# Will this change to a Trainium2 kernel pass its check?

The kernel runs 3 model parts in a row (vith, stable3, phimoe) on the 8 cores of one Trainium2 chip. It is written with Tile and Bass and kept as a source tree under src/, which a build step joins into one file. The check builds it, runs it in the instruction-level simulator with the race detector on, and compares the outputs with a reference. The source before the change passes.

## The change

~~~diff
--- a/src/phimoe/experts.py
+++ b/src/phimoe/experts.py
@@ -51,7 +51,7 @@
     yield out
 def output(cx, hid, t, give, part, first):
     nc, jobs = cx.nc, []
-    rows = cx.arena.tile("p_rows")
+    rows = [cx.arena.tile(f"p_rows{i}") for i in range(2)]
     for i, (a, b) in enumerate(spans(C.WIDTH, 1024)):
         ps = cx.bank("sc", [P, 2 * 512], F32)
         def fill(ps=ps, a=a, b=b):
@@ -62,16 +62,16 @@
                         w = t["down"][k, 2 * C.FULL if f == C.FULL else x * C.FULL + f, a + c : a + d]
                         ins = nc.tensor.matmul(ps[half, c:d], hid[k, f, half], w, start=f == 0, stop=f == C.FULL)
             return ins
-        jobs.append(Job(ps, fill, "dve" if i else "act", copy(rows[:, a:b], ps[:]), [rows]))
+        jobs.append(Job(ps, fill, "dve" if i else "act", copy(rows[i][:], ps[:]), [rows[i]]))
     cx.pipe.run(jobs, [hid, t["down"]])
     yield
     for i in range(2):
         if first:
-            wide_rows(cx, [give[:, i, :]], lambda k, a, b: rows[:, a:b], C.WIDTH, lambda a, b: (part, part[:, i, a:b]), 0, [give, rows])
+            wide_rows(cx, [give[:, i, :]], lambda k, a, b: rows[a // 1024][:, a % 1024 : (b - 1) % 1024 + 1], C.WIDTH, lambda a, b: (part, part[:, i, a:b]), 0, [give, *rows])
         else:
             for a, b in spans(C.WIDTH, 512):
                 ps = cx.bank("mm", [P, 512], F32)
-                nc.tensor.matmul(ps[:], give[:, i, :], rows[:, a:b], start=True, stop=True)
+                nc.tensor.matmul(ps[:], give[:, i, :], rows[a // 1024][:, a % 1024 : a % 1024 + 512], start=True, stop=True)
                 nc.vector.tensor_tensor(out=part[:, i, a:b], in0=ps[:], in1=part[:, i, a:b], op=ALU.add)
         yield
 def one_pass(cx, p, route, x, t, part):
--- a/src/phimoe/plan.py
+++ b/src/phimoe/plan.py
@@ -11,7 +11,8 @@
     "p_act": ((P, 448), F32, 12, 12),
     "p_hid": ((P, 448), BF16, 12, 12),
     "p_hidT": ((P, 4, P), BF16, 12, 12),
-    "p_rows": ((P, 2048), BF16, 12, 12),
+    "p_rows0": ((P, 1024), BF16, 12, 12),
+    "p_rows1": ((P, 1024), BF16, 12, 12),
     "p_part": ((P, 2, 2048), BF16, 12, 13),
     "p_got": ((P, 8, 512), BF16, 10, 14),
     "p_y": ((P, 512), BF16, 13, 14),
--- a/src/schedule.py
+++ b/src/schedule.py
@@ -19,7 +19,7 @@
 from src.vith.plan import PLAN as V_PLAN
 from src.vith.stages import Vith
 LIMIT = 163000
-SEED = 3899
+SEED = 33581
 DRAMS = {f"y0{p}": (2 * P, V.WIDTH) for p in V.PAIRS} | {f"y1{g}": (2 * P, S.WIDTH) for g in S.GROUPS} | {"y2": (2 * P, M.WIDTH)}
 def program(tc, ins, outs):
     cx = Context(tc, ins, outs)
@@ -67,7 +67,7 @@
     run(c)
     load(m.expert_loads(1), r["s_gotA"])
     r.open("p_x")
-    weave(s.qkv("B"), {3: [lambda: s.residual("B"), experts_norm(s, m)], 6: [lambda: v.out("C")]})
+    weave(s.qkv("B"), {3: [lambda: s.residual("B")], 4: [experts_norm(s, m)], 6: [lambda: v.out("C")]})
     r.open("p_got", "s_gotB", "s_gottB", *DRAMS)
     load(m.down_loads(), r["p_x"])
     weave(s.attention("B"), {0: [m.route.load_count]})
~~~

## Review

The diff splits p_rows into two tiles, changes SEED, and moves experts_norm from slot 3 to slot 4 of the weave in src/schedule.py. What do the lines around that weave show about the order of residual and experts_norm, and where SEED goes?

~~~text
$ cat -n src/schedule.py | sed -n '1,80p'
1	import concourse.bass as bass
2	from src.common.arena import Arena
3	from src.common.base import P, ROWS
4	from src.common.context import Context
5	from src.common.matmul import warm
6	from src.common.order import run, some, weave
7	from src.common.outputs import store
8	from src.common.pipe import Pipe
9	from src.common.rounds import Rounds
10	from src.common.rows import Blocks
11	from src.common.stream import Stream
12	from src.phimoe import config as M
13	from src.phimoe.plan import PLAN as P_PLAN
14	from src.phimoe.stages import Phimoe
15	from src.stable3 import config as S
16	from src.stable3.plan import PLAN as S_PLAN
17	from src.stable3.stages import Stable3
18	from src.vith import config as V
19	from src.vith.plan import PLAN as V_PLAN
20	from src.vith.stages import Vith
21	LIMIT = 163000
22	SEED = 3899
23	DRAMS = {f"y0{p}": (2 * P, V.WIDTH) for p in V.PAIRS} | {f"y1{g}": (2 * P, S.WIDTH) for g in S.GROUPS} | {"y2": (2 * P, M.WIDTH)}
24	def program(tc, ins, outs):
25	    cx = Context(tc, ins, outs)
26	    cx.arena = Arena(cx, V_PLAN | S_PLAN | P_PLAN, LIMIT, SEED)
27	    cx.stream, cx.pipe, cx.rounds = Stream(cx), Pipe(cx, "pipe"), Rounds(cx, DRAMS)
28	    with tc.manual_schedule():
29	        order(cx)
30	    cx.close()
31	def start(cx, v, s, m):
32	    first, rest = v.loads()
33	    cx.stream.load(first + m.gate_loads() + rest + s.loads())
34	    cx.pid = cx.nc.sync.partition_id()
35	    cx.pid_rows = bass.ds(cx.pid * ROWS, ROWS)
36	    v.own_rows()
37	    cx.rounds.open("v_gotoA", "v_gotoB", "v_hTA", "v_hTB", "v_hTC", "v_gotmA")
38	    cx.blocks = {g: Blocks(cx, V.BLOCKS, n, V.PAIR_ROWS, f"v_{g}") for g, n in V.ROWS_OF.items()}
39	    cx.blocks["out"] = Blocks(cx, S.BLOCKS, P // S.BLOCKS, ROWS, "s")
40	    steps = v.qkv()
41	    warm(cx, 20)
42	    finish = [lambda b=b: b.finish(cx) for b in cx.blocks.values()]
43	    weave(steps, {2: [m.routes()], 6: finish[:1], 7: finish[1:2], 8: [finish[2], *v.vectors()]})
44	def order(cx):
45	    v, s, m = Vith(cx), Stable3(cx), Phimoe(cx)
46	    load, r = cx.stream.load, cx.rounds
47	    start(cx, v, s, m)
48	    weave(v.attention(), {1: [s.prepare], 3: [lambda: load(s.low_loads(), r["v_gotoA"])], 4: [v.rows("A")]})
49	    run(s.bias_row())
50	    fold = s.fold()
51	    weave(v.mlp("A"), {1: [v.rows("B")], 4: [some(fold, 3)]})
52	    r.open("s_xA", "v_gotmB", "s_xB")
53	    loads = m.loads()
54	    load(loads + m.expert_loads(0), r["v_gotmA"])
55	    picks = s.picks()
56	    weave(v.mlp("B"), {-1: [fold, fold], 1: [some(picks, 1)], 4: [s.hand_over("A", lambda: v.out("A") or v.y["A"])]})
57	    c = v.mlp("C")
58	    weave(some(c, 5), {-1: [picks], 0: [m.vectors]})
59	    run(fold, picks)
60	    s.heads()
61	    load(s.out_loads())
62	    weave(s.qkv("A"), {2: [s.hand_over("B", lambda: v.out("B") or v.y["B"])]})
63	    r.open("s_gotA", "s_gottA")
64	    weave(s.attention("A"), {0: [lambda: s.residual("A"), some(c, 1)], 2: [some(c, 1)]})
65	    run(s.share("A"))
66	    r.open("v_gotmC")
67	    run(c)
68	    load(m.expert_loads(1), r["s_gotA"])
69	    r.open("p_x")
70	    weave(s.qkv("B"), {3: [lambda: s.residual("B"), experts_norm(s, m)], 6: [lambda: v.out("C")]})
71	    r.open("p_got", "s_gotB", "s_gottB", *DRAMS)
72	    load(m.down_loads(), r["p_x"])
73	    weave(s.attention("B"), {0: [m.route.load_count]})
74	    r.now.to_root(v.sends() + s.sends("A"))
75	    run(s.share("B"))
76	    store(cx, v.stores() + s.stores("A"))
77	    run(m.experts())
78	    s.out("B")
79	    r.now.to_root(s.sends("B"))
80	    m.out()
~~~

The lines show Arena(cx, plans, LIMIT, SEED) on line 26 and weave from src.common.order on line 6; slot 4 is inside s.qkv("B"), whose step count is not shown. How does src/common/arena.py use the plan spans and SEED to place tiles?

~~~text
$ cat -n src/common/arena.py | sed -n '1,60p'
1	import random
2	from src.common.base import BF16, F32
3	GRAIN = 32
4	def bytes_of(shape, dtype):
5	    n = 4 if dtype == F32 else 2
6	    for d in shape[1:]:
7	        n *= d
8	    return -(-n // GRAIN) * GRAIN
9	def _first_fit(plan, order):
10	    at = {}
11	    for name in order:
12	        shape, dtype, first, last = plan[name]
13	        size = bytes_of(shape, dtype)
14	        taken = sorted((at[m], at[m] + bytes_of(*plan[m][:2])) for m in at if plan[m][2] <= last and first <= plan[m][3])
15	        pos = 0
16	        for a, b in taken:
17	            if pos + size <= a:
18	                break
19	            pos = max(pos, b)
20	        at[name] = pos
21	    return at, max(at[n] + bytes_of(*plan[n][:2]) for n in at)
22	def place(plan, limit, seeds):
23	    size = {n: bytes_of(*plan[n][:2]) for n in plan}
24	    best = 0
25	    for seed in seeds:
26	        rng = random.Random(seed)
27	        noise = {n: size[n] * (plan[n][3] - plan[n][2] + 1) ** (0, 0.3, 1)[seed % 3] * (1 + rng.uniform(-0.6, 0.6)) for n in plan}
28	        at, top = _first_fit(plan, sorted(plan, key=lambda n: (-noise[n], plan[n][2], n)))
29	        if top <= limit:
30	            return at
31	        best = min(best or top, top)
32	    need = max((sum(size[n] for n in plan if plan[n][2] <= ph <= plan[n][3]), ph) for ph in range(20))
33	    raise AssertionError(f"arena: {best} bytes, limit {limit}; {need[0]} are live in phase {need[1]}")
34	class Arena:
35	    def __init__(self, cx, plan, limit, seed):
36	        self.plan, self.at = plan, place(plan, limit, range(seed, seed + 300))
37	        self.top = max(self.at[n] + bytes_of(*plan[n][:2]) for n in plan)
38	        self.pool = cx.pool("arena", 1)
39	    def tile(self, name):
40	        shape, dtype, _, _ = self.plan[name]
41	        return self.pool.tile(list(shape), dtype, name=name, offset=self.at[name])
42	class Banks:
43	    PLAN = {"tp": (0, 1), "mm": (2, 3), "sc": (4, 6)}
44	    def __init__(self, cx):
45	        self.pool, self.turn = cx.psum("banks", 1), dict.fromkeys(self.PLAN, 0)
46	        self.size = cx.nc.PSUM_BANK_SIZE_BYTES
47	    def __call__(self, kind, shape, dtype):
48	        banks = self.PLAN[kind]
49	        at = banks[self.turn[kind] % len(banks)]
50	        self.turn[kind] += 1
51	        return self.pool.tile(shape, dtype, name=kind, offset=at * self.size)
~~~

arena.py lines 9 to 31 place tiles by first fit over phase spans, trying 300 seeds from SEED, and raise on line 33 if none fits; offsets may change for every tile. src/schedule.py imports weave from src.common.order: how does weave run slots 3 and 4, and what happens to a slot that is not reached?

~~~text
$ cat -n src/common/order.py | sed -n '1,40p'
1	def pipeline(n, *stages):
2	    for step in range(n + max(lag for lag, _ in stages)):
3	        for lag, f in stages:
4	            if 0 <= step - lag < n:
5	                f(step - lag)
6	        yield step
7	def weave(main, fillers=()):
8	    live, fillers = [], dict(fillers)
9	    def fill(step):
10	        for f in fillers.get(step, ()):
11	            if hasattr(f, "__next__"):
12	                live.append(f)
13	            else:
14	                f()
15	        for g in live[::-1]:
16	            if next(g, live) is live:
17	                live.remove(g)
18	    fill(-1)
19	    for step, _ in enumerate(main):
20	        fill(step)
21	    run(*live)
22	def run(*gens):
23	    for g in gens:
24	        for _ in g:
25	            pass
26	def chain(*gens):
27	    for g in gens:
28	        yield from g
29	def some(gen, n):
30	    for _ in range(n):
31	        if next(gen, gen) is gen:
32	            return
33	        yield
~~~

order.py lines 7 to 21 advance live fillers once per main step and drain them on line 21, so a slot that main never reaches is skipped silently. The diff moves experts_norm and splits p_rows: where in src/ are these, the phimoe tiles p_x and p_part, and s.qkv defined and used?

~~~text
$ grep -rnE 'experts_norm|def qkv|def residual|p_rows|"p_part|"p_x|"p_got|"p_hid|def wide_rows|def copy|class Job|def experts|expert_loads|down_loads|def load_count' src
src/stable3/stages.py:38:    def qkv(self, g):
src/stable3/stages.py:48:    def residual(self, g):
src/stable3/rows.py:9:def residual(cx, group, y0, picks):
src/schedule.py:54:    load(loads + m.expert_loads(0), r["v_gotmA"])
src/schedule.py:68:    load(m.expert_loads(1), r["s_gotA"])
src/schedule.py:69:    r.open("p_x")
src/schedule.py:70:    weave(s.qkv("B"), {3: [lambda: s.residual("B"), experts_norm(s, m)], 6: [lambda: v.out("C")]})
src/schedule.py:71:    r.open("p_got", "s_gotB", "s_gottB", *DRAMS)
src/schedule.py:72:    load(m.down_loads(), r["p_x"])
src/schedule.py:85:def experts_norm(s, m):
src/common/pipe.py:24:def copy(out, in_):
src/common/matmul.py:7:def wide_rows(cx, lhs, rhs, width, put, turn, reads):
src/vith/stages.py:15:    def qkv(self):
src/phimoe/stages.py:16:    def expert_loads(self, x):
src/phimoe/stages.py:17:        return weights.expert_loads(self.cx, self.t, x)
src/phimoe/stages.py:18:    def down_loads(self):
src/phimoe/stages.py:19:        return weights.down_loads(self.cx, self.t)
src/phimoe/stages.py:27:        buf, n = cx.rounds["p_x"], C.BLOCKS * ROWS
src/phimoe/stages.py:29:        cx.rounds.now.gather("p_x", moves, "R (b j) c -> S (R j) b c", alone=True, j=ROWS)
src/phimoe/stages.py:31:    def experts(self):
src/phimoe/stages.py:32:        cx, part = self.cx, self.cx.arena.tile("p_part")
src/phimoe/stages.py:33:        yield from experts.steps(cx, self.route, cx.rounds["p_x"], self.t, part)
src/phimoe/stages.py:34:        cx.rounds.now.deal("p_got", part[:], cx.blocks["out"], C.BLOCK)
src/phimoe/stages.py:36:        self.y = rows.layer_out(self.cx, self.cx.rounds["p_got"], self.x)
src/phimoe/experts.py:26:    act, hid = cx.arena.tile("p_act"), cx.arena.tile("p_hid")
src/phimoe/experts.py:43:    out = cx.arena.tile("p_hidT")
src/phimoe/experts.py:54:    rows = cx.arena.tile("p_rows")
src/phimoe/route.py:40:    def load_count(self):
src/phimoe/plan.py:8:    "p_x": ((P, 2, 2048), BF16, 9, 12),
src/phimoe/plan.py:12:    "p_hid": ((P, 448), BF16, 12, 12),
src/phimoe/plan.py:13:    "p_hidT": ((P, 4, P), BF16, 12, 12),
src/phimoe/plan.py:14:    "p_rows": ((P, 2048), BF16, 12, 12),
src/phimoe/plan.py:15:    "p_part": ((P, 2, 2048), BF16, 12, 13),
src/phimoe/plan.py:16:    "p_got": ((P, 8, 512), BF16, 10, 14),
src/phimoe/weights.py:13:def expert_loads(cx, t, x):
src/phimoe/weights.py:19:def down_loads(cx, t):
~~~

The grep put the p_rows tile at src/phimoe/experts.py line 54 as its only allocation, copy in src/common/pipe.py, wide_rows in src/common/matmul.py. The hunk uses Job with a reads or writes list [rows[i]]: how does src/common/pipe.py run jobs, and what does that last list do?

~~~text
$ cat -n src/common/pipe.py | sed -n '1,60p'
1	from collections import namedtuple
2	Job = namedtuple("Job", "bank fill who empty tiles")
3	class Pipe:
4	    def __init__(self, cx, name):
5	        self.cx, self.name = cx, name
6	        self.pe, self.act, self.dve = (cx.tc.alloc_semaphore(f"{name}_{x}") for x in ("pe", "act", "dve"))
7	    def run(self, jobs, reads):
8	        nc, engines = self.cx.nc, {"act": (self.cx.nc.scalar, self.act), "dve": (self.cx.nc.vector, self.dve)}
9	        count, emptied = dict.fromkeys(engines, 0), {}
10	        done = {(self.pe, len(jobs)): list(reads)}
11	        with self.cx.tc.tile_critical(name=self.name, done=done):
12	            for i, job in enumerate(jobs):
13	                if id(job.bank) in emptied:
14	                    nc.tensor.wait_ge(*emptied[id(job.bank)])
15	                job.fill().then_inc(self.pe, 1)
16	                engine, sem = engines[job.who]
17	                engine.wait_ge(self.pe, i + 1)
18	                job.empty(engine).then_inc(sem, 1)
19	                count[job.who] += 1
20	                emptied[id(job.bank)] = sem, count[job.who]
21	                done.setdefault((sem, count[job.who]), []).extend([job.bank, *job.tiles])
22	    def after(self, engine, who, n):
23	        engine.wait_ge(self.act if who == "act" else self.dve, n)
24	def copy(out, in_):
25	    return lambda engine: (engine.copy if hasattr(engine, "activation") else engine.tensor_copy)(out=out, in_=in_)
~~~

The same grep put wide_rows at src/common/matmul.py line 7; the hunk now passes it rows[a // 1024] with a slice ending at (b - 1) % 1024 + 1 and [give, *rows]. Which chunk widths does wide_rows use, and what does it do with reads?

~~~text
$ cat -n src/common/matmul.py | sed -n '1,50p'
1	from src.common.base import F32, P, spans
2	from src.common.pipe import Job, copy
3	def accumulate(cx, out, lhs, rhs):
4	    for k, x in enumerate(lhs):
5	        ins = cx.nc.tensor.matmul(out, x, rhs(k), start=k == 0, stop=k == len(lhs) - 1)
6	    return ins
7	def wide_rows(cx, lhs, rhs, width, put, turn, reads):
8	    jobs, banks = [], {}
9	    for i, (a, b) in enumerate(spans(width, 1024)):
10	        kind, n = ("sc", i % 2) if b - a > 512 else ("mm", 0)
11	        if (kind, n) not in banks:
12	            banks[kind, n] = cx.bank(kind, [P, 1024 if kind == "sc" else 512], F32)
13	        bank, (tile, out) = banks[kind, n], put(a, b)
14	        def fill(bank=bank, a=a, b=b):
15	            for c, d in spans(b - a):
16	                ins = accumulate(cx, bank[:, c:d], lhs, lambda k: rhs(k, a + c, a + d))
17	            return ins
18	        jobs.append(Job(bank, fill, "dve" if (i + turn) % 2 else "act", copy(out, bank[:, : b - a]), [tile]))
19	    cx.pipe.run(jobs, reads)
20	def warm(cx, n, columns=512):
21	    ps = cx.bank("tp", [P, 512], F32)
22	    for _ in range(n):
23	        cx.nc.tensor.matmul(ps[:, :columns], cx.c.ident[:], cx.c.filler[:, :columns], start=True, stop=True)
~~~

The grep showed rows allocated on line 54 of src/phimoe/experts.py, inside output, which the hunk rewrites. Does any other generator there read rows?

~~~text
$ cat -n src/phimoe/experts.py | sed -n '1,80p'
1	from src.common.base import ACT, ALU, BF16, F32, P, spans
2	from src.common.matmul import wide_rows
3	from src.common.order import run
4	from src.common.pipe import Job, copy
5	from src.phimoe import config as C
6	HALVES = [slice(x * C.SIDE, (x + 1) * C.SIDE) for x in range(C.EXPERTS)]
7	def gathered(cx, x, pick, t):
8	    nc = cx.nc
9	    h = [cx.arena.tile(f"p_picked{i}") for i in range(2)]
10	    for part in range(2):
11	        ps = cx.bank("sc", [P, 8, P], F32)
12	        for k in range(8):
13	            block = slice((part * 8 + k) * P, (part * 8 + k + 1) * P)
14	            for i in range(2):
15	                nc.tensor.matmul(ps[:, k, :], x[:, i, block], pick[:, i].rearrange("p x s -> p (x s)"), start=i == 0, stop=i == 1)
16	        for k in range(8):
17	            at = slice(part * 8 + k, part * 8 + k + 1)
18	            src, g, b = ps[:, k, :], t["g_m"][:, at], t["b_m"][:, at]
19	            if part == 0 and k >= 4:
20	                nc.scalar.activation(h[part][:, k, :], src, ACT.Identity, bias=b, scale=g)
21	            else:
22	                nc.vector.tensor_scalar(out=h[part][:, k, :], in0=src, scalar1=g, scalar2=b, op0=ALU.mult, op1=ALU.add)
23	        yield h
24	def hidden(cx, h, t):
25	    nc, jobs = cx.nc, []
26	    act, hid = cx.arena.tile("p_act"), cx.arena.tile("p_hid")
27	    for n in ("gate", "up"):
28	        ps = cx.bank("mm", [P, 512], F32)
29	        def fill(n=n, ps=ps):
30	            for k in range(C.NK):
31	                for x, half in enumerate(HALVES):
32	                    ins = nc.tensor.matmul(ps[half, : C.HIDDEN], h[k // 8][:, k % 8, half], t[n, x][:, k, :], start=k == 0, stop=k == C.NK - 1)
33	            return ins
34	        def empty(engine, n=n, ps=ps):
35	            if n == "gate":
36	                return engine.activation(act[:], ps[:, : C.HIDDEN], ACT.Silu)
37	            cx.pipe.after(engine, "act", 1)
38	            return engine.tensor_tensor(out=hid[:], in0=ps[:, : C.HIDDEN], in1=act[:], op=ALU.mult)
39	        jobs.append(Job(ps, fill, "act" if n == "gate" else "dve", empty, [act] if n == "gate" else [act, hid]))
40	    cx.pipe.run(jobs, [*h, *(t[n, x] for n in ("gate", "up") for x in range(C.EXPERTS))])
41	    yield
42	    ps = cx.bank("tp", [P, 8, P], BF16)
43	    out = cx.arena.tile("p_hidT")
44	    for f in range(C.FULL):
45	        nc.tensor.transpose(out=ps[:, f, :], in_=hid[:, f * P : (f + 1) * P], identity=cx.c.ident[:])
46	    for half in HALVES:
47	        nc.tensor.transpose(out=ps[half, C.FULL, half], in_=hid[half, C.FULL * P :], identity=cx.c.ident[half, half])
48	    nc.vector.tensor_copy(out=out[:, : C.FULL, :], in_=ps[:, : C.FULL, :])
49	    for half in HALVES:
50	        nc.vector.tensor_copy(out=out[half, C.FULL, half], in_=ps[half, C.FULL, half])
51	    yield out
52	def output(cx, hid, t, give, part, first):
53	    nc, jobs = cx.nc, []
54	    rows = cx.arena.tile("p_rows")
55	    for i, (a, b) in enumerate(spans(C.WIDTH, 1024)):
56	        ps = cx.bank("sc", [P, 2 * 512], F32)
57	        def fill(ps=ps, a=a, b=b):
58	            for c, d in spans(b - a):
59	                for f in range(C.FULL + 1):
60	                    for x, half in enumerate(HALVES):
61	                        k = half if f == C.FULL else slice(0, P)
62	                        w = t["down"][k, 2 * C.FULL if f == C.FULL else x * C.FULL + f, a + c : a + d]
63	                        ins = nc.tensor.matmul(ps[half, c:d], hid[k, f, half], w, start=f == 0, stop=f == C.FULL)
64	            return ins
65	        jobs.append(Job(ps, fill, "dve" if i else "act", copy(rows[:, a:b], ps[:]), [rows]))
66	    cx.pipe.run(jobs, [hid, t["down"]])
67	    yield
68	    for i in range(2):
69	        if first:
70	            wide_rows(cx, [give[:, i, :]], lambda k, a, b: rows[:, a:b], C.WIDTH, lambda a, b: (part, part[:, i, a:b]), 0, [give, rows])
71	        else:
72	            for a, b in spans(C.WIDTH, 512):
73	                ps = cx.bank("mm", [P, 512], F32)
74	                nc.tensor.matmul(ps[:], give[:, i, :], rows[:, a:b], start=True, stop=True)
75	                nc.vector.tensor_tensor(out=part[:, i, a:b], in0=ps[:], in1=part[:, i, a:b], op=ALU.add)
76	        yield
77	def one_pass(cx, p, route, x, t, part):
78	    if p:
79	        run(route.matrices(p))
80	    pick, give = route.tables
~~~

pipe.py lines 10 to 21 list each job's tiles under its engine's count; matmul.py lines 15 to 16 pass absolute a + c to the new rhs; experts.py line 54 is the sole p_rows. Open hazards: placement, critical-section waits for rows[i], and the delayed experts_norm against v.out("C") at 6. What does experts_norm hold?

~~~text
$ cat -n src/schedule.py | sed -n '78,110p'
78	    s.out("B")
79	    r.now.to_root(s.sends("B"))
80	    m.out()
81	    r.now.to_root(m.sends())
82	    store(cx, s.stores("B"))
83	    store(cx, m.stores())
84	    r.close()
85	def experts_norm(s, m):
86	    s.out("A")
87	    yield from m.hand_over(s.y["A"][0])
~~~

Lines 85 to 87 of src/schedule.py run s.out("A") on the first advance of the generator, then yield from m.hand_over; its step count is not there. The earlier grep put the p_x gather at line 29 of src/phimoe/stages.py. In which step does that gather occur, and what does hand_over hold across yields?

~~~text
$ cat -n src/phimoe/stages.py | sed -n '1,50p'
1	from src.common.base import ROWS
2	from src.common.outputs import sends
3	from src.phimoe import config as C, experts, route, rows, weights
4	class Phimoe:
5	    def __init__(self, cx):
6	        self.cx = cx
7	    def gate_loads(self):
8	        self.gates, loads = weights.gate_loads(self.cx)
9	        return loads
10	    def routes(self):
11	        self.route = route.Route(self.cx, self.gates)
12	        return self.route.steps()
13	    def loads(self):
14	        self.t, loads = weights.loads(self.cx)
15	        return loads
16	    def expert_loads(self, x):
17	        return weights.expert_loads(self.cx, self.t, x)
18	    def down_loads(self):
19	        return weights.down_loads(self.cx, self.t)
20	    def vectors(self):
21	        for n in ("g_m", "b_m"):
22	            self.t[n].finish(self.cx)
23	    def hand_over(self, x):
24	        self.x, cx, blocks = x, self.cx, self.cx.blocks["out"]
25	        for h in rows.norm(cx, x, blocks):
26	            yield
27	        buf, n = cx.rounds["p_x"], C.BLOCKS * ROWS
28	        moves = [(buf[:, t, :].rearrange("p (b c) -> p b c", b=C.BLOCKS), h[t * n : (t + 1) * n, : C.BLOCK]) for t in range(2)]
29	        cx.rounds.now.gather("p_x", moves, "R (b j) c -> S (R j) b c", alone=True, j=ROWS)
30	        yield
31	    def experts(self):
32	        cx, part = self.cx, self.cx.arena.tile("p_part")
33	        yield from experts.steps(cx, self.route, cx.rounds["p_x"], self.t, part)
34	        cx.rounds.now.deal("p_got", part[:], cx.blocks["out"], C.BLOCK)
35	    def out(self):
36	        self.y = rows.layer_out(self.cx, self.cx.rounds["p_got"], self.x)
37	    def sends(self):
38	        return sends(self.cx, "y2", [(0, self.y[:])], self.cx.blocks["out"])
39	    @staticmethod
40	    def stores():
41	        return [("y2", 2, 0)]
~~~

The earlier grep put qkv at line 38 and residual at line 48 of src/stable3/stages.py; s.out("A") and the step count of qkv are open from src/schedule.py lines 70 and 86. Where do the steps of qkv come from, and which tiles do out and residual touch?

~~~text
$ cat -n src/stable3/stages.py | sed -n '20,95p'
20	        return weights.fold(self.cx, self.t)
21	    def heads(self):
22	        self.hs = Heads(self.cx, "s", C.HEADS, C.TILES, C.SCALE, True)
23	        self.turn = Turned(self.cx)
24	    def picks(self):
25	        pairs = list(dict.fromkeys((p[0], p[1]) for p in C.PIECES + C.TAILS))
26	        self.pick = Picks(self.cx, pairs, self.cx.blocks["A"], self.cx.blocks["out"], "s_pick")
27	        yield
28	        yield from self.pick.finish(self.cx)
29	    def hand_over(self, g, out):
30	        cx = self.cx
31	        y0 = self.x[g] = out()
32	        for x in rows.norm(cx, y0[:], cx.blocks["A"]):
33	            yield
34	        buf, n, w = cx.rounds[f"s_x{g}"], cx.blocks["A"].inner, y0.shape[1]
35	        moves = [(buf[:, :, b * w : (b + 1) * w], x[b * n : (b + 1) * n, :]) for b in range(cx.blocks["A"].n)]
36	        cx.rounds.now.gather(f"s_x{g}", moves, "R (t j) c -> S (R j) t c", t=2)
37	        yield
38	    def qkv(self, g):
39	        return qkv.steps(self.cx, self.hs, g, self.cx.rounds[f"s_x{g}"], self.t, self.t["bias"])
40	    def attention(self, g):
41	        yield from attention.mix_steps(self.cx, self.hs, g, self)
42	    def share(self, g):
43	        cx, A = self.cx, self.cx.arena
44	        part, tail = A.tile(f"s_part{g}"), A.tile(f"s_tail{g}")
45	        yield from attention.share(cx, self.turn, self.mix, self.t["wo"], part, tail)
46	        cx.rounds.now.deal(f"s_got{g}", part[:], cx.blocks["out"], C.NB)
47	        cx.rounds.now.deal(f"s_gott{g}", tail[:], cx.blocks["out"], C.LB)
48	    def residual(self, g):
49	        self.x[g, "blocks"] = rows.residual(self.cx, g, self.x[g], self.pick)
50	    def out(self, g):
51	        r = self.cx.rounds
52	        self.y[g] = rows.layer_out(self.cx, g, r[f"s_got{g}"], r[f"s_gott{g}"], self.x[g, "blocks"])
53	    def sends(self, g):
54	        y, z = self.y[g]
55	        return sends(self.cx, f"y1{g}", [(0, y[:]), (C.NEXT, z[:])], self.cx.blocks["out"])
56	    @staticmethod
57	    def stores(g):
58	        return [(f"y1{g}", 1, C.GROUPS[g][0] * 128)]
~~~

phimoe/stages.py lines 23 to 30 yield once per norm step, then gather p_x; stable3/stages.py delegates qkv to qkv.steps, so its step count stays open. Slot 4 may put the end of hand_over after v.out("C") at 6. Which plan entries last into phase 9 or later?

~~~text
$ grep -rnE ', (8|9|1[0-9])\)(,|$| for)' src
src/stable3/plan.py:3:    "s_w": ((P, 3, 10, 320), BF16, 0, 9),
src/stable3/plan.py:6:    "s_bias": ((P, 3, 320), BF16, 1, 9),
src/stable3/plan.py:7:    "s_wo": ((P, 3, 2560), BF16, 6, 11),
src/stable3/plan.py:8:    "s_qkT": ((P, 8, 512), BF16, 6, 10),
src/stable3/plan.py:9:    "s_v": ((P, 4, 4, 81), BF16, 6, 10),
src/stable3/plan.py:10:    "mixT0": ((P, 3, P), BF16, 6, 11),
src/stable3/plan.py:11:    "mixT1": ((P, 3, P), BF16, 6, 11),
src/stable3/plan.py:12:    "s_pick": ((64, 8, P), BF16, 4, 9),
src/stable3/plan.py:14:for g, opened, qkv, res, proj, shares, out in (("A", 3, 6, 7, 7, 7, 9), ("B", 3, 9, 9, 11, 10, 13)):
src/stable3/plan.py:22:        f"s_y{g}": ((P, 512), BF16, out, 14),
src/stable3/plan.py:23:        f"s_z{g}": ((P, 128), BF16, out, 14),
src/common/stream.py:20:                nc.sync.dma_start(out=out, in_=in_).then_inc(ring[i % RING], 16)
src/vith/plan.py:9:    "v_up": ((P, 10, 640), BF16, 0, 8),
src/vith/plan.py:10:    "v_down": ((P, 5, 1280), BF16, 0, 8),
src/vith/plan.py:26:        f"v_y{p}": ((64, 640), BF16, out, 12),
src/phimoe/plan.py:2:PLAN = {f"p_{n}{x}": ((P, 16, 448), BF16, 9 if x else 4, 12) for n in ("gate", "up") for x in range(2)}
src/phimoe/plan.py:4:    "p_down": ((P, 7, 2048), BF16, 10, 12),
src/phimoe/plan.py:5:    "p_pick": ((P, 2, 2, 64), BF16, 0, 12),
src/phimoe/plan.py:6:    "p_gated": ((P, 2, 2, 64), BF16, 0, 12),
src/phimoe/plan.py:7:    "p_give": ((P, 2, P), BF16, 0, 12),
src/phimoe/plan.py:8:    "p_x": ((P, 2, 2048), BF16, 9, 12),
src/phimoe/plan.py:9:    "p_picked0": ((P, 8, P), BF16, 12, 12),
src/phimoe/plan.py:10:    "p_picked1": ((P, 8, P), BF16, 12, 12),
src/phimoe/plan.py:11:    "p_act": ((P, 448), F32, 12, 12),
src/phimoe/plan.py:12:    "p_hid": ((P, 448), BF16, 12, 12),
src/phimoe/plan.py:13:    "p_hidT": ((P, 4, P), BF16, 12, 12),
src/phimoe/plan.py:14:    "p_rows": ((P, 2048), BF16, 12, 12),
src/phimoe/plan.py:15:    "p_part": ((P, 2, 2048), BF16, 12, 13),
src/phimoe/plan.py:16:    "p_got": ((P, 8, 512), BF16, 10, 14),
src/phimoe/plan.py:17:    "p_y": ((P, 512), BF16, 13, 14),
~~~

The matching plan lines show p_rows in phase 12 alone, p_x in 9 to 12, v_up and v_down ending in 8; they show neither norm tiles nor offsets. schedule.py line 9 names src.common.rounds, and p_x may take new bytes and be sent later: what does open do there?

~~~text
$ cat -n src/common/rounds.py | sed -n '1,80p'
1	from src.common.base import BF16
2	from src.common.exchange import Round
3	class Rounds:
4	    def __init__(self, cx, drams):
5	        self.cx, self.drams, self.buf, self.now = cx, drams, {}, None
6	    def open(self, *names):
7	        self.close()
8	        for n in names:
9	            self.buf[n] = self.cx.dram(f"{n}_all", list(self.drams[n]), BF16) if n in self.drams else self.cx.arena.tile(n)
10	        self.now = Round(self.cx, {n: self.buf[n][tuple(slice(None) for _ in self.buf[n].shape)] for n in names}, names[0])
11	    def close(self):
12	        if self.now:
13	            self.now.close()
14	        self.now = None
15	    def __getitem__(self, name):
16	        return self.buf[name]
~~~

rounds.py lines 6 to 10 close the old round, take the tile and build a Round; its waits lie in src.common.exchange, unread. Pipe accounting follows from the printed lines; arena fit and the later hand_over against v.out("C") stay open. Does the changed kernel pass the check?

## Verdict

1. The change splits p_rows into two phase-12 tiles, changes SEED, and starts experts_norm at slot 4.
2. Before, experts.py line 65 listed rows under both act and dve counts. Now rows[0] is listed under act and rows[1] under dve, each the engine that writes it (pipe.py lines 16 to 21). The release list becomes [give, *rows]. How tile_critical honours that list was not read.
3. Bounds: matmul.py line 16 passes absolute a + c and a + d. An end of 1024 or 2048 maps to 1024; the other branch maps 512-wide chunks to 0 or 512. Wrong values from indexing are closed.
4. Memory: arena.py line 14 separates tiles with overlapping phases under any seed; lines 25 to 33 try 300 seeds. Whether one fits 163000 was not computed, so out of memory is open but unlikely.
5. Order: order.py lines 15 to 21 drain experts_norm before line 71 of schedule.py, so p_x is sent before the next round opens and before down_loads. Slot 4 precedes slot 6, likely reached in the old passing run.
6. The risk that weighs most is open: hand_over may now end after v.out("C") at slot 6. A shared scratch or reused arena byte there could deadlock. The norm body, the v.out body and exchange were not read. It likely comes out well.

Forecast: passes.

## The check

~~~text
tile_stack_vith_stable3_phimoe.py: 38 modules, 1411 lines
Relative error of output 0 in the simulator: 3.508e-03
Relative error of output 1 in the simulator: 5.115e-03
Relative error of output 2 in the simulator: 6.182e-03
1 passed
~~~

## What the pass rests on

The check printed 1 passed with relative errors 3.508e-03, 5.115e-03 and 6.182e-03, so the prediction held. pipe.py line 21 lists job tiles under engine counts and line 11 hands that list to tile_critical. Where in lib/concourse is tile_critical and its done argument defined?

~~~text
$ grep -rnE 'tile_critical|done' lib/concourse
(library or docs, not printed)
~~~

The grep pointed to lib/concourse/tile_rust.pyi lines 849 to 854 for tile_critical and its done mapping of semaphore and count to buffers. What does the text after line 849 say about waits?

~~~text
$ cat -n lib/concourse/tile_rust.pyi | sed -n '846,925p'
(library or docs, not printed)
~~~

Those stub lines give the signature of tile_critical without its rules on waits. The docs folder may describe done. Which docs lines state what done= requires?

~~~text
$ grep -rnE 'done=|`done`|tile_critical\(' docs
(library or docs, not printed)
~~~

The grep pointed to docs/trainium-docs/programming-models/02-tile.md lines 135 to 160: where more than one key lists the same tile, every one of those values has to be reached, and counting starts at the section's entry. How does it treat a listed tile?

~~~text
$ cat -n docs/trainium-docs/programming-models/02-tile.md | sed -n '116,168p'
(library or docs, not printed)
~~~

Those rules say that, with done=, code after the section waits for the value of a listed tile where it depends on what the body did with that tile; line 65 of experts.py, keying rows[i] to its own writer, is likely decisive. Which passes take the branch with first false?

~~~text
$ cat -n src/phimoe/experts.py | sed -n '50,112p'
50	        nc.vector.tensor_copy(out=out[half, C.FULL, half], in_=ps[half, C.FULL, half])
51	    yield out
52	def output(cx, hid, t, give, part, first):
53	    nc, jobs = cx.nc, []
54	    rows = [cx.arena.tile(f"p_rows{i}") for i in range(2)]
55	    for i, (a, b) in enumerate(spans(C.WIDTH, 1024)):
56	        ps = cx.bank("sc", [P, 2 * 512], F32)
57	        def fill(ps=ps, a=a, b=b):
58	            for c, d in spans(b - a):
59	                for f in range(C.FULL + 1):
60	                    for x, half in enumerate(HALVES):
61	                        k = half if f == C.FULL else slice(0, P)
62	                        w = t["down"][k, 2 * C.FULL if f == C.FULL else x * C.FULL + f, a + c : a + d]
63	                        ins = nc.tensor.matmul(ps[half, c:d], hid[k, f, half], w, start=f == 0, stop=f == C.FULL)
64	            return ins
65	        jobs.append(Job(ps, fill, "dve" if i else "act", copy(rows[i][:], ps[:]), [rows[i]]))
66	    cx.pipe.run(jobs, [hid, t["down"]])
67	    yield
68	    for i in range(2):
69	        if first:
70	            wide_rows(cx, [give[:, i, :]], lambda k, a, b: rows[a // 1024][:, a % 1024 : (b - 1) % 1024 + 1], C.WIDTH, lambda a, b: (part, part[:, i, a:b]), 0, [give, *rows])
71	        else:
72	            for a, b in spans(C.WIDTH, 512):
73	                ps = cx.bank("mm", [P, 512], F32)
74	                nc.tensor.matmul(ps[:], give[:, i, :], rows[a // 1024][:, a % 1024 : a % 1024 + 512], start=True, stop=True)
75	                nc.vector.tensor_tensor(out=part[:, i, a:b], in0=ps[:], in1=part[:, i, a:b], op=ALU.add)
76	        yield
77	def one_pass(cx, p, route, x, t, part):
78	    if p:
79	        run(route.matrices(p))
80	    pick, give = route.tables
81	    for h in gathered(cx, x, pick, t):
82	        yield
83	    for hid in hidden(cx, h, t):
84	        yield
85	    yield from output(cx, hid, t, give, part, p == 0)
86	def steps(cx, route, x, t, part):
87	    yield from one_pass(cx, 0, route, x, t, part)
88	    later(cx, 1, route, x, t, part)
89	def later(cx, p, route, x, t, part):
90	    if p < C.PASSES:
91	        with cx.tc.If(route.most > p * C.SLOTS, preferred_fallthrough_block=False):
92	            for _ in one_pass(cx, p, route, x, t, part):
93	                pass
94	            later(cx, p + 1, route, x, t, part)
~~~

Lines 86 to 91 of experts.py put first false under a runtime condition, so the inputs may never reach it. In the first branch sc banks likely mask the done keys. The phase span in the plan then weighs most: what happens if p_rows1 no longer claims phase 12?

The plan span 12, 12 makes arena.py line 14 keep p_rows1 apart from tiles live in phase 12, such as p_down, the gate and up weights and p_x. With span 15, 15 no tile in the printed plan lines overlaps it, so line 15 likely gives it byte 0, over a live neighbour. experts.py allocates p_rows1 on line 54, while the weights and p_x are still needed by the later passes of line 92. The tile slot should then wait for a release that follows it in program order, so the build should report a deadlock of tile slots.

~~~diff
--- a/src/phimoe/plan.py
+++ b/src/phimoe/plan.py
@@ -12,7 +12,7 @@
     "p_hid": ((P, 448), BF16, 12, 12),
     "p_hidT": ((P, 4, P), BF16, 12, 12),
     "p_rows0": ((P, 1024), BF16, 12, 12),
-    "p_rows1": ((P, 1024), BF16, 12, 12),
+    "p_rows1": ((P, 1024), BF16, 15, 15),
     "p_part": ((P, 2, 2048), BF16, 12, 13),
     "p_got": ((P, 8, 512), BF16, 10, 14),
     "p_y": ((P, 512), BF16, 13, 14),
~~~

Deadlock at the build: Tile's scheduler likely finds p_rows1 waiting for the slot of a tile that is still live in phase 12, such as p_down, a gate or up weight, p_x or p_got.

~~~text
tile_stack_vith_stable3_phimoe.py: 38 modules, 1411 lines
E   concourse.bass_interp.DeadlockException: Deadlock detected!
E   Tile p_rows1_5728 (needed by I-8572, InstRemoteWaitInc from src/common/pipe.py:11) is waiting for a slot of tag 'offset=0 bytes=2048 bufs=1 align_bytes=32' of pool 'arena' (bufs=1); live tiles on the bytes of that tag's free slots: p_gate0_1454.
E   If tiles on the same bytes must be live at the same time, give one of them other bytes, for example with offset= or a larger ring window.
Core 0 deadlocked waiting for tile slot p_rows1_5728 (space=SB, bytes=262144, tag=Some("offset=0 bytes=2048 bufs=1 align_bytes=32_arena_125")) in I-8572
(cores stuck: [0]; every core's waits and its program are in check.log)
1 failed
~~~

## Why

In the changed kernel, src/phimoe/plan.py gives p_rows0 and p_rows1 the span 12 to 12 that p_rows had, and line 14 of src/common/arena.py keeps tiles with overlapping spans on separate bytes, so neither half shares bytes with p_gate0, whose span is 4 to 12. That version passed. With p_rows1 at span 15 to 15, Tile's scheduler stopped the build: p_rows1 waited for its slot at offset 0 while p_gate0 was live on those bytes. This bears out the span of p_rows1; the runs do not isolate the new SEED, the done entries from src/common/pipe.py or the move of experts_norm to slot 4.

In these runs, row tiles declared for phase 12 held, whole or split, and a half declared for phase 15 deadlocked on the live p_gate0.

Read before the verdict: src/schedule.py:1-80, src/common/arena.py:1-60, src/common/order.py:1-40, src/common/pipe.py:1-60, src/common/matmul.py:1-50, src/phimoe/experts.py:1-80, src/schedule.py:78-110, src/phimoe/stages.py:1-50, src/stable3/stages.py:20-95, src/common/rounds.py:1-80.
